# Will this change to a Trainium2 kernel pass its check?

The kernel runs 3 model parts in a row (qwen306, citri, f5) on the 8 cores of one Trainium2 chip. It is written with Tile and Bass and kept as a source tree under src/, which a build step joins into one file. The check builds it, runs it in the instruction-level simulator with the race detector on, and compares the outputs with a reference. The source before the change passes.

## The change

~~~diff
--- a/src/common/stream.py
+++ b/src/common/stream.py
@@ -1,10 +1,22 @@
 from src.common.arena import BF16, P, RING
 from src.common.order import Section
 SEMS = 12
+PIECE = 2048
+UNDERWAY = 3
 class Item:
     def __init__(self, name, cols, parts):
         self.name, self.cols, self.parts = name, cols, parts
         self.at = self.t = self.sem = self.mark = self.section = self.freed = None
+def pieces(item):
+    for view, src in item.parts:
+        out = view(item.t)
+        if len(out.shape) < 3:
+            yield out, src
+            continue
+        step = max(1, PIECE // (2 * out.shape[2]))
+        for k0 in range(0, out.shape[1], step):
+            k1 = min(k0 + step, out.shape[1])
+            yield out[:, k0:k1, :], src[:, k0:k1, :]
 class Stream:
     def __init__(self, kit):
         self.kit = kit
@@ -26,6 +38,7 @@
         with Section(self.kit, f"stream_{last}") as s:
             self.pump(s, last)
     def pump(self, s, last, engine=None):
+        underway = []
         while self.issued < len(self.order):
             item = self.order[self.issued]
             self.issued += 1
@@ -33,8 +46,11 @@
                 assert before.freed, f"{item.name} would overwrite {before.name}, still in use"
                 if before.freed[0] is s:
                     s.sp.need(before.freed[1])
-            for view, src in item.parts:
-                item.mark = s.dma(item.sem, view(item.t), src, engine)
+            for out, src in pieces(item):
+                if engine is None:
+                    s.sp.need(*underway[:-UNDERWAY + 1][-1:])
+                item.mark = s.dma(item.sem, out, src, engine)
+                underway.append(item.mark)
             item.section = s
             s.ends_at(item.mark, item.t)
             if item.name == last:
~~~

## Review

The diff lets Stream.pump cut parts of three dimensions into pieces and, where no engine is given, adds a wait on an earlier piece through s.sp.need. In src/common/stream.py from the diff, which semaphore does each item get, how is it shared, and where does the pump stop?

~~~text
$ cat -n src/common/stream.py | sed -n '1,70p'
1	from src.common.arena import BF16, P, RING
2	from src.common.order import Section
3	SEMS = 12
4	class Item:
5	    def __init__(self, name, cols, parts):
6	        self.name, self.cols, self.parts = name, cols, parts
7	        self.at = self.t = self.sem = self.mark = self.section = self.freed = None
8	class Stream:
9	    def __init__(self, kit):
10	        self.kit = kit
11	        self.sems = [kit.tc.alloc_semaphore(f"ring{i}") for i in range(SEMS)]
12	        self.items, self.order, self.issued, self.head = {}, [], 0, 0
13	    def plan(self, loads, elsewhere={}):
14	        for name, cols, parts in loads:
15	            self.items[name] = item = Item(name, cols, parts)
16	            item.at, item.sem = elsewhere.get(name), self.sems[len(self.order) % SEMS]
17	            if item.at is None:
18	                item.at = self.head if self.head + 2 * cols <= RING else 0
19	                self.head = item.at + (2 * cols + 31) // 32 * 32
20	            item.t = self.kit.arena.at(f"w_{name}", [P, cols], BF16, item.at)
21	            self.order.append(item)
22	    def overwritten(self, item):
23	        end = item.at + 2 * item.cols
24	        return [o for o in self.order[: self.order.index(item)] if o.at < end and item.at < o.at + 2 * o.cols]
25	    def fill(self, last):
26	        with Section(self.kit, f"stream_{last}") as s:
27	            self.pump(s, last)
28	    def pump(self, s, last, engine=None):
29	        while self.issued < len(self.order):
30	            item = self.order[self.issued]
31	            self.issued += 1
32	            for before in self.overwritten(item):
33	                assert before.freed, f"{item.name} would overwrite {before.name}, still in use"
34	                if before.freed[0] is s:
35	                    s.sp.need(before.freed[1])
36	            for view, src in item.parts:
37	                item.mark = s.dma(item.sem, view(item.t), src, engine)
38	            item.section = s
39	            s.ends_at(item.mark, item.t)
40	            if item.name == last:
41	                return item
42	    def use(self, s, name):
43	        item = self.items[name]
44	        assert item.section is not None, f"{name} is not loaded yet"
45	        return item, (item.mark if item.section is s else None)
46	    def free(self, s, name, mark):
47	        self.items[name].freed = (s, mark)
48	        s.ends_at(mark, self.items[name].t)
~~~

Lines 11, 16 and 29-41 show twelve semaphores assigned in plan order modulo SEMS, and a pump that stops after the item named last. The Section import on line 2 leads to src/common/order.py. What do need, dma and ends_at do there, and how is a mark's count computed?

~~~text
$ cat -n src/common/order.py | sed -n '1,80p'
1	from typing import NamedTuple
2	class Mark(NamedTuple):
3	    lane: object
4	    n: int
5	class Lane:
6	    def __init__(self, engine, sem):
7	        self.engine, self.sem, self.n, self.seen = engine, sem, 0, {}
8	    def __call__(self, inst):
9	        inst.then_inc(self.sem, 1)
10	        self.n += 1
11	        return Mark(self, self.n)
12	    def need(self, *marks):
13	        for m in marks:
14	            if m is not None and self.seen.get(m.lane, 0) < m.n:
15	                self.engine.wait_ge(m.lane.sem, m.n)
16	                self.seen[m.lane] = m.n
17	class Section:
18	    def __init__(self, kit, name):
19	        self.kit, self.name, nc = kit, name, kit.nc
20	        self.pe = Lane(nc.tensor, kit.sems["pe"])
21	        self.act = Lane(nc.scalar, kit.sems["act"])
22	        self.dve = Lane(nc.vector, kit.sems["dve"])
23	        self.pool = Lane(nc.gpsimd, kit.sems["pool"])
24	        self.sp = Lane(nc.sync, kit.sems["sp"])
25	        self.dmas, self.ends, self.done = {}, {}, {}
26	    def __enter__(self):
27	        self.guard = self.kit.tc.tile_critical(name=self.name, done=self.done)
28	        self.guard.__enter__()
29	        return self
30	    def dma(self, sem, out, in_, engine=None):
31	        lane = self.dmas.setdefault(id(sem), Lane(None, sem))
32	        (engine or self.kit.nc.sync).dma_start(out=out, in_=in_).then_inc(sem, 16)
33	        lane.n += 16
34	        return Mark(lane, lane.n)
35	    def ends_at(self, mark, *tensors):
36	        for t in tensors:
37	            self.ends[id(t)] = (t, mark)
38	    def __exit__(self, *exc):
39	        if exc[0] is None:
40	            for t, mark in self.ends.values():
41	                self.done.setdefault((mark.lane.sem, mark.n), []).append(t[:])
42	            for lane in (self.pe, self.act, self.dve, self.pool, self.sp, *self.dmas.values()):
43	                if lane.n:
44	                    self.done.setdefault((lane.sem, lane.n), [])
45	        return self.guard.__exit__(*exc)
~~~

Lines 30-34 add 16 per transfer on one lane per semaphore, and need waits for a threshold in between. Hazards: that threshold met by a later piece's increments, wrong slices of a part, SP blocked, reuse of ring bytes. Where are pump, fill and plan called, and with which engine?

~~~text
$ grep -rnE '\.pump\(|\.fill\(|\.plan\(|Stream\(|stream\.free|stream\.use|def loads|\.sems\b' src
src/citri/mix.py:87:        items = [k.stream.use(s, f"cup{b}{g}") for g in range(3)]
src/citri/mix.py:112:            k.stream.free(s, f"cup{b}{j}", up[j])
src/citri/mix.py:142:        downs = [k.stream.use(s, f"cdown{b}{j}") for j in range(3)]
src/citri/mix.py:187:            k.stream.free(s, f"cdown{b}{j}", y[-1])
src/citri/gate.py:42:            k.stream.pump(s, fill)
src/citri/gate.py:47:        w, _ = k.stream.use(s, f"cse{b}")
src/citri/gate.py:77:        k.stream.free(s, f"cse{b}", last)
src/citri/plan.py:42:def loads(ins):
src/schedule.py:28:    k.stream.plan([*qplan.loads(k.ins), *blocks[0], *mod])
src/schedule.py:29:    k.stream.plan(blocks[1], cplan.PLACES)
src/schedule.py:30:    k.stream.plan(rest, fplan.PLACES)
src/schedule.py:42:    k.stream.fill("up2")
src/schedule.py:53:        k.stream.fill("cse1")
src/qwen306/start.py:11:        k.stream.pump(s, "wq")
src/qwen306/start.py:12:        k.stream.pump(s, "wv", nc.scalar)
src/qwen306/start.py:26:    k.stream.fill("wo3")
src/qwen306/mlp.py:21:            item, loaded = k.stream.use(s, f"{w}{j}")
src/qwen306/mlp.py:47:            k.stream.pump(s, fill)
src/qwen306/mlp.py:53:    item = [k.stream.use(s, f"down{j}") for j in range(GROUPS)]
src/qwen306/plan.py:56:def loads(ins):
src/qwen306/attention.py:54:            k.stream.pump(s, fill)
src/qwen306/late.py:21:        item, loaded = k.stream.use(s, f"{name}{g}")
src/qwen306/late.py:26:        k.stream.free(s, f"{name}{g}", m)
src/qwen306/late.py:45:        items = [k.stream.use(s, f"down{j}")[0].t for j in range(HT // 4)]
src/qwen306/late.py:51:            k.stream.free(s, f"down{j}", m)
src/qwen306/qkv.py:15:        self.w, self.scaled = {n: k.stream.use(s, f"w{n}")[0].t for n, _, _ in QKV}, {}
src/qwen306/qkv.py:153:            self.k.stream.free(s, f"w{name}", self.pe_q[7])
src/qwen306/oproj.py:23:    need = [k.stream.use(s, f"wo{j}") for j in range(4)]
src/qwen306/oproj.py:45:        k.stream.free(s, f"wo{j}", heads)
src/common/kit.py:11:        self.sems = {n: tc.alloc_semaphore(f"lane_{n}") for n in LANES}
src/common/kit.py:15:        self.stream = Stream(self)
src/common/stream.py:11:        self.sems = [kit.tc.alloc_semaphore(f"ring{i}") for i in range(SEMS)]
src/common/stream.py:16:            item.at, item.sem = elsewhere.get(name), self.sems[len(self.order) % SEMS]
src/common/stream.py:27:            self.pump(s, last)
src/common/order.py:20:        self.pe = Lane(nc.tensor, kit.sems["pe"])
src/common/order.py:21:        self.act = Lane(nc.scalar, kit.sems["act"])
src/common/order.py:22:        self.dve = Lane(nc.vector, kit.sems["dve"])
src/common/order.py:23:        self.pool = Lane(nc.gpsimd, kit.sems["pool"])
src/common/order.py:24:        self.sp = Lane(nc.sync, kit.sems["sp"])
src/common/exchange.py:13:        inc = sum(self.cc.remote_dma_broadcast_einops(out, src, remote_sem=self.cc.sems[sem], rearrange=pattern) for out, src in pairs)
(64 lines in all)
~~~

Pump runs on the default engine in gate.py:42, mlp.py:47, attention.py:54 and start.py:11, and with nc.scalar in start.py:12. The threshold hazard rests on how a transfer raises its semaphore. Which lines of docs say whether the 16 increments of a transfer arrive together and whether transfers of one queue finish in order?

~~~text
$ grep -rnE '(then_inc|increment|semaphore).*(DMA|dma|16|race)|(DMA|dma).*(increment|semaphore|order|out of order|FIFO|in flight)|race detector' docs
(library or docs, not printed)
~~~

The list of callers names src/qwen306/plan.py:56 as one place where parts are defined, and start.py:11 as a pump that loads wq on the default engine. Do the views of the parts have three dimensions, and are pieces of 2048 bytes more than three for an item?

~~~text
$ cat -n src/qwen306/plan.py | sed -n '20,80p'
20	    "junk": (28672, [P, 2, 384], BF16),
21	    "stat": (45056, [P, 128], F32),
22	    "qkT": (45568, [P, 3, 1024], BF16),
23	    "V": (30208, [P, 8, 130], BF16),
24	    "mix": (34816, [P, 2, 256], BF16),
25	    "peak": (36416, [P, 16], F32),
26	    "rinv": (36480, [P, 16], F32),
27	    **{f"prob{i}": (4096 * i, [P, 2, 1024], BF16) for i in range(2)},
28	    "probT": (8192, [P, 2, 2048], BF16),
29	    "wsq": (53760, [P, 2048], BF16),
30	    "wsk": (64000, [P, 1024], BF16),
31	    "wsv": (18432, [P, 1024], BF16),
32	    **{f"mix{side}{half}": (at, [P, 8, 2, 64], BF16)
33	       for side, half, at in (("S", "A", 53760), ("S", "B", 55808), ("R", "A", 57856), ("R", "B", 59904))},
34	    "xo": (61952, [P, 1024], BF16),
35	    "xoT": (64000, [P, 8, 128], BF16),
36	    "x2T": (0, [P, 8, 128], F32),
37	    "sqT": (16384, [P, 8, 128], BF16),
38	    "h2T": (18432, [P, 8, 128], BF16),
39	    "hidO": (20480, [P, 12, EARLY], BF16),
40	    "hidP": (4096, [P, 12, EARLY], BF16),
41	    "h2P": (8576, [P, 8, EARLY], BF16),
42	    "h2S": (14720, [P, 8, EARLY], BF16),
43	    **{f"part{side}{i}": (at + 1920 * i, [P, (6, 2)[i], EARLY], F32) for side, at in (("S", 10624), ("R", 70144)) for i in range(2)},
44	    "sil": (36864, [P, 2, 4 * EARLY], F32),
45	    "h2L": (22880, [P, 2, 8, LATE], BF16),
46	    "hidL": (24416, [P, 12, 2 * LATE], BF16),
47	    "silL0": (26720, [P, 8 * LATE], F32),
48	    "silL1": (28256, [P, 8 * LATE], F32),
49	    "xL": (6656, [P, 8, LATE], F32),
50	    "partSL": (49152, [P, 8, LATE], F32),
51	    "partRL": (50688, [P, 8, LATE], F32),
52	    "rb": (30720, [P, 128], F32),
53	    "y0T": (31232, [P, 8, 128], BF16),
54	}
55	IN_RING = {f"y0all{i}": (at, [P, 8, c1 - c0], BF16) for i, (at, (c0, c1)) in enumerate(zip((40960, 47104, 53248), PIECES))}
56	def loads(ins):
57	    def cut(k):
58	        return lambda t: t[:].rearrange("p (k n) -> p k n", k=k)
59	    def rows(w):
60	        return w.rearrange("(k p) n -> p k n", p=P)
61	    out = [(f"w{w}", 8 * n, [(cut(8), ins[f"qwen306_w_{w}"].rearrange("(p k) n -> p k n", k=8))]) for w, _, n in QKV]
62	    for j in range(4):
63	        out.append((f"wo{j}", 4096, [(cut(4), rows(ins["qwen306_w_o"][512 * j : 512 * (j + 1), :]))]))
64	    for j in range(GROUPS):
65	        for w in ("gate", "up"):
66	            out.append((f"{w}{j}", 4096, [(cut(8), rows(ins[f"qwen306_w_{w}"][:, 512 * j : 512 * (j + 1)]))]))
67	    for j in range(GROUPS):
68	        out.append((f"down{j}", 4096, [(cut(4), rows(ins["qwen306_w_down"][512 * j : 512 * (j + 1), :]))]))
69	    return out
~~~

Lines 58-61 and 63 show parts of three dimensions: cut(4) on 4096 columns gives 1024 columns, or 2048 bytes, per k, so step is 1 and wo0 makes four pieces on one semaphore. The grep in docs pointed to lines 131-152 of docs/trainium-docs/engines/05-dma-engines.md. Do they order pieces on one SP ring, or leave a partial count ambiguous?

~~~text
$ cat -n docs/trainium-docs/engines/05-dma-engines.md | sed -n '129,156p'
(library or docs, not printed)
~~~

The threshold hazard also rests on the rule that the race detector applies to a wait that lies below the total of a shared semaphore. Which lines of lib/concourse hold the check for a semaphore met by several increments in flight?

~~~text
$ grep -rnE '[Ss]emaphore ?[Rr]ace|[Rr]ace ?[Dd]etect|sem_race|ambiguous' lib/concourse
(library or docs, not printed)
~~~

Line 131 puts an increment behind the earlier writes of its own SDMA engine, and line 152 states that, with two transfers in flight on one semaphore, the later one can fill the earlier one's threshold. The grep pointed to race_detector.pyi:42 and 112. Does the stub describe when SemaphoreRace is raised, and is one ring treated as ordered?

~~~text
$ cat -n lib/concourse/race_detector.pyi | sed -n '1,72p'
(library or docs, not printed)
~~~

The previous lines left open how the detector itself treats increments. In race_detector.pyi from the class at line 112, which the grep named, which methods take a wait, an increment or a DMA queue, and do they state an order among transfers of one queue?

~~~text
$ cat -n lib/concourse/race_detector.pyi | sed -n '112,190p'
(library or docs, not printed)
~~~

The stub names SemaphoreRace and, at line 125, a ring-prefix proof, but does not state when a wait is refused. Line 152 says that a threshold can be met too early when two transfers in flight use the same semaphore. Which lines of docs tie two transfers in flight on one semaphore to an error of the detector?

~~~text
$ grep -rnE 'SemaphoreRace|[Ss]emaphore race|(race detector|simulator|CoreSim).{0,200}(in flight|one semaphore|same semaphore|intermediate)|(in flight|one semaphore|same semaphore).{0,200}(race detector|simulator|CoreSim)' docs
(nothing)
~~~

The rule of the detector is not yet shown by the stub. Do the Python or stub lines under lib/concourse state how a wait on a semaphore with unordered increments is reported, and under which exception?

~~~text
$ grep -rnE 'SemaphoreRace|other increments|increments? .{0,60}(in flight|not ordered|unordered|concurrent)|prove_dma_ring_prefix|one DMA in flight' lib/concourse
(library or docs, not printed)
~~~

The two greps showed no rule for when SemaphoreRace is raised; what stands is line 152 of 05-dma-engines.md. start.py:11 and start.py:26 were named as the callers. Is wo3 filled without an engine, so that wo0's four pieces meet the SP wait, and what stands behind the wq and wv pumps?

~~~text
$ cat -n src/qwen306/start.py | sed -n '1,50p'
1	from src.common.order import Section
2	from src.f5.setup import load as f5_load
3	def start(k):
4	    nc, ins, q, c = k.nc, k.ins, k.q, k.consts
5	    x = ins["qwen306_x"]
6	    load_x = lambda s, i: s.dma(k.loads[i], q[f"xin{i}"][:], x[128 * i : 128 * (i + 1), :])
7	    with Section(k, "qwen_start") as s:
8	        c.build(s)
9	        ga = s.dma(k.loads[9], q["ga16"][:], ins["qwen306_g_a"].rearrange("(p k) -> p k", k=8), nc.scalar)
10	        xin = [load_x(s, 0)]
11	        k.stream.pump(s, "wq")
12	        k.stream.pump(s, "wv", nc.scalar)
13	        c.load_rows(s, k.loads[8], {n: ins[f"qwen306_{n}"] for n in ("g_qn", "g_kn", "g_m")}, 0, nc.scalar)
14	        nc.scalar.preload_act_table_set("natural_log_exp_and_others")
15	        xin += [load_x(s, i) for i in range(1, 4)]
16	        load = lambda sem, out, src: s.dma(k.loads[sem], out, src.rearrange("(i p) f -> p i f", p=128))
17	        cs, sn = load(10, q["cos"][:], ins["qwen306_cos"]), load(11, q["sin"][:], ins["qwen306_sin"])
18	        xin += [load_x(s, i) for i in range(4, 8)]
19	        for i in range(8):
20	            s.ends_at(xin[i], q[f"xin{i}"])
21	        s.ends_at(cs, q["cos"])
22	        s.ends_at(sn, q["sin"])
23	        s.dve.need(ga)
24	        m = s.dve(nc.vector.tensor_copy(q["ga"][:], q["ga16"][:]))
25	        s.ends_at(m, q["ga"], q["ga16"])
26	    k.stream.fill("wo3")
27	def vectors(k):
28	    ins, c = k.ins, k.consts
29	    with Section(k, "vectors") as s:
30	        vec = lambda b, names: {f"{n}{b}": ins[f"citri_{n}{b}"] for n in names}
31	        c.load_rows(s, k.loads[0], {n: v for b in (0, 1) for n, v in vec(b, ("taps", "g_a", "b_a", "b_down", "b_ex", "ls")).items()}, 1)
32	        f5 = {f"f5_{n}": ins[f"f5_{n}"] for n in ("cond", "b_mod", "b_q", "b_k", "b_v", "b_o", "b_up", "b_down")}
33	        f5_load(k, s)
34	        c.load_rows(s, k.loads[1], {**vec(0, ("b_up", "b_sq")), **vec(1, ("b_up", "b_sq")), **f5}, 2)
~~~

start.py:26 fills up to wo3 without an engine, so wo0's pieces do meet the SP wait; behind the wq pump stand the wv pump on nc.scalar and SP loads in lines 15-18. The threshold hazard likely fires, on order.py:30-34 and line 152 of 05-dma-engines.md. The citri and f5 parts and ring reuse between sections were not opened. Which result does the check give for the changed kernel?

## Verdict

1. The change splits a part with three dimensions along k. plan.py:58 and 63 give wo0 four slices of 1024 columns; at 2 bytes each that is 2048 bytes, so step is 1 and wo0 has four pieces. All four use the one item.sem set in stream.py:16.
2. Before, pump issued each part on item.sem without a wait between; readers took the item's last mark, the total.
3. Now underway[:-2][-1:] is the third-last mark. Ahead of piece 4, SP waits for piece 1's mark, 16, through order.py:12-16. Pieces 2 and 3 have been issued on the same semaphore, with marks 32 and 48 (order.py:30-34), and SP has not waited for piece 1 before issuing them.
4. The main risk is that wait. Lines 147-152 of 05-dma-engines.md: SDMA engines finish independently, and increments of a later transfer can fill an earlier threshold. Line 131 puts an increment behind the earlier writes of its own SDMA engine. So different increments can meet the wait for 16; start.py:26 reaches it on SP. The detector's own rule was not seen, so its report is likely.
5. Deadlock: the wait names a transfer issued earlier on SP, and nothing read makes that transfer wait for SP; likely no cycle.
6. Slices: plan.py:58-61 cuts out and src alike along k. Other parts stay open.
7. Ring reuse: the freed wait of stream.py:32-35 still precedes the pieces; reuse across sections was not opened, and stays open with less weight.

Forecast: semaphore race.

## The check

~~~text
tile_stack_qwen306_citri_f5.py: 34 modules, 2118 lines
E   concourse.bass_interp.WorkerRaceCondition: Worker process crashed during simulation: 1 (exit code 1), 2 (exit code 1), 3 (exit code 1), 4 (exit code 1), 5 (exit code 1), 6 (exit code 1), 7 (exit code 1), 8 (exit code 1)
E   Worker 1 raised bass_rust.SemaphoreRace: SP (I-375) waits for semaphore $121 ring3 >= 16, which can be met by SP (I-371) (incremented it to 16) and also by SP (I-373) (incremented it to 48): on hardware the wait may pass after either.
E   (The other workers' errors are in this exception's `raised`, and on stderr.)
1 failed
~~~

## Finding the cause

The check answered with a SemaphoreRace: SP I-375 waits for ring3 at 16, which I-371 and I-373 can both meet. For a cure that waits for an item's total it is open how sections count a shared semaphore and whether it is cleared between them. Where does tile.py define tile_critical and its done argument, and treat its semaphores?

~~~text
$ grep -rnE 'tile_critical|\bdone\b|alloc_semaphore|sem_clear|clear.{0,30}semaphore|semaphore.{0,40}(clear|zero|reset)' lib/concourse/tile.py
(library or docs, not printed)
~~~

The message names ring3 alone. Other workers may have raised on other semaphores or instructions. Which semaphores and instructions does check.log print for them?

~~~text
$ grep -rnE 'SemaphoreRace|Race|Error' check.log
29:bass_rust.SemaphoreRace: SP (I-375) waits for semaphore $121 ring3 >= 16, which can be met by SP (I-371) (incremented it to 16) and also by SP (I-373) (incremented it to 48): on hardware the wait may pass after either.
43:bass_rust.SemaphoreRace: SP (I-375) waits for semaphore $121 ring3 >= 16, which can be met by SP (I-371) (incremented it to 16) and also by SP (I-373) (incremented it to 48): on hardware the wait may pass after either.
57:bass_rust.SemaphoreRace: SP (I-375) waits for semaphore $121 ring3 >= 16, which can be met by SP (I-371) (incremented it to 16) and also by SP (I-373) (incremented it to 48): on hardware the wait may pass after either.
71:bass_rust.SemaphoreRace: SP (I-375) waits for semaphore $121 ring3 >= 16, which can be met by SP (I-371) (incremented it to 16) and also by SP (I-373) (incremented it to 48): on hardware the wait may pass after either.
85:bass_rust.SemaphoreRace: SP (I-375) waits for semaphore $121 ring3 >= 16, which can be met by SP (I-371) (incremented it to 16) and also by SP (I-373) (incremented it to 48): on hardware the wait may pass after either.
99:bass_rust.SemaphoreRace: SP (I-375) waits for semaphore $121 ring3 >= 16, which can be met by SP (I-371) (incremented it to 16) and also by SP (I-373) (incremented it to 48): on hardware the wait may pass after either.
113:bass_rust.SemaphoreRace: SP (I-375) waits for semaphore $121 ring3 >= 16, which can be met by SP (I-371) (incremented it to 16) and also by SP (I-373) (incremented it to 48): on hardware the wait may pass after either.
127:bass_rust.SemaphoreRace: SP (I-375) waits for semaphore $121 ring3 >= 16, which can be met by SP (I-371) (incremented it to 16) and also by SP (I-373) (incremented it to 48): on hardware the wait may pass after either.
141:E   concourse.bass_interp.WorkerRaceCondition: Worker process crashed during simulation: 1 (exit code 1), 2 (exit code 1), 3 (exit code 1), 4 (exit code 1), 5 (exit code 1), 6 (exit code 1), 7 (exit code 1), 8 (exit code 1)
142:E   Worker 1 raised bass_rust.SemaphoreRace: SP (I-375) waits for semaphore $121 ring3 >= 16, which can be met by SP (I-371) (incremented it to 16) and also by SP (I-373) (incremented it to 48): on hardware the wait may pass after either.
~~~

The first item with ring3 is the fourth in plan order by stream.py:16. Which lines of src define QKV, whose length sets how many items stand ahead of wo0?

~~~text
$ grep -rnE '^(QKV|RING|GROUPS|PIECES|PLACES)\b|QKV =|parts\b|cut\(|rows\(|lambda t:' src
src/citri/mix.py:15:    x.all_gather((k.t["parts"][:], k.t["part"][:], "R p f -> S p R f"))
src/citri/output.py:7:def own_rows(k, s):
src/citri/output.py:9:    qwen = late.rows(k, s, 0, 64, 1)
src/citri/output.py:17:def rows(k):
src/citri/gate.py:44:        total = m = s.dve(nc.vector.tensor_reduce(out=t["pool"][:], in_=t["parts"][:].rearrange("p r f -> p f r"), axis=AX.X, op=ALU.add))
src/citri/gate.py:81:        s.ends_at(total, t["parts"])
src/citri/plan.py:30:    "parts": (21024, [P, 8, 6], F32),
src/citri/plan.py:41:PLACES = {"cup10": WORK + 36864, "cup11": WORK + 43008, "cup12": 40960, "cdown10": 47104, "cse1": 53248, "cdown11": 114688, "cdown12": 120832}
src/citri/plan.py:43:    def cut(k):
src/citri/plan.py:44:        return lambda t: t[:, 0:3072].rearrange("p (k n) -> p k n", k=k)
src/citri/plan.py:45:    def rows(w):
src/citri/plan.py:49:            yield f"cup{b}{j}", 3072, [(cut(6), rows(ins[f"citri_w_up{b}"][:, 512 * j : 512 * (j + 1)]))]
src/citri/plan.py:51:            yield f"cdown{b}{j}", 3072, [(cut(4), rows(ins[f"citri_w_down{b}"][512 * j : 512 * (j + 1), :]))]
src/citri/plan.py:53:            (lambda t: t[:, 0:576].rearrange("p (k n) -> p k n", k=6), rows(ins[f"citri_w_sq{b}"])),
src/citri/plan.py:54:            (lambda t: t[0:96, 576:1344], ins[f"citri_w_ex{b}"][:, :]),
src/schedule.py:58:    with exchange(k, t["parts"][:], mod[0], sems=2) as x:
src/schedule.py:64:    with exchange(k, t["parts"][:], *(out for out, _, _ in entry), sems=3) as x:
src/schedule.py:70:        f5_attention.norm(k, lambda s: citri_output.own_rows(k, s), "fup3")
src/schedule.py:73:    f, q, rows = k.f, k.q, (qwen_output.rows(k, 0, 64), citri_output.rows(k))
src/schedule.py:81:    parts, rows = [(f[f"y2all{i}"][:], f[f"y2all{i}"][:, 0]) for i in range(PARTS)], qwen_output.rows(k, 64, 128)
src/schedule.py:82:    with exchange(k, *(out[:, 1:] for out, _ in (*parts, *rows)), stream="out", sems=PARTS + 1) as x:
src/schedule.py:83:        x.enter_zero(*(out[:, 1:] for out, _ in (*parts, *rows)))
src/schedule.py:89:        x.to_zero(*([part] for part in parts), entered=True)
src/qwen306/config.py:6:GROUPS = HID // 512
src/qwen306/config.py:13:PIECES = (0, 384), (384, 768), (768, 1024)
src/qwen306/output.py:3:def rows(k, lo, hi):
src/qwen306/start.py:13:        c.load_rows(s, k.loads[8], {n: ins[f"qwen306_{n}"] for n in ("g_qn", "g_kn", "g_m")}, 0, nc.scalar)
src/qwen306/start.py:31:        c.load_rows(s, k.loads[0], {n: v for b in (0, 1) for n, v in vec(b, ("taps", "g_a", "b_a", "b_down", "b_ex", "ls")).items()}, 1)
src/qwen306/start.py:34:        c.load_rows(s, k.loads[1], {**vec(0, ("b_up", "b_sq")), **vec(1, ("b_up", "b_sq")), **f5}, 2)
src/qwen306/plan.py:3:QKV = (("q", 0, 256), ("k", 256, 128), ("v", 384, 128))
src/qwen306/plan.py:57:    def cut(k):
src/qwen306/plan.py:58:        return lambda t: t[:].rearrange("p (k n) -> p k n", k=k)
src/qwen306/plan.py:59:    def rows(w):
src/qwen306/plan.py:61:    out = [(f"w{w}", 8 * n, [(cut(8), ins[f"qwen306_w_{w}"].rearrange("(p k) n -> p k n", k=8))]) for w, _, n in QKV]
src/qwen306/plan.py:63:        out.append((f"wo{j}", 4096, [(cut(4), rows(ins["qwen306_w_o"][512 * j : 512 * (j + 1), :]))]))
src/qwen306/plan.py:66:            out.append((f"{w}{j}", 4096, [(cut(8), rows(ins[f"qwen306_w_{w}"][:, 512 * j : 512 * (j + 1)]))]))
src/qwen306/plan.py:68:        out.append((f"down{j}", 4096, [(cut(4), rows(ins["qwen306_w_down"][512 * j : 512 * (j + 1), :]))]))
src/qwen306/attention.py:41:            self.a = a = Attention(k, s, [i + 1 for i in ORDER], q, self.scores, self.collect, self.room, lambda u: u < 2 * EARLY or 7 in x.ev_r, lambda t: t in (LAST, LAST + 1), lambda kt: (x.ev_q[kt], x.ones), lambda: (a.exp[2 * EARLY - 1],))
src/qwen306/late.py:62:def rows(k, s, lo, hi, bank, ready=None):
src/qwen306/late.py:80:        rows(k, s, 64, 128, 6, m)()
(67 lines in all)
~~~

check.log prints the same ring3 wait for the 8 workers, and QKV's widths (plan.py:3) make wo0 the first item with four pieces. The grep in tile.py did not show where tile_critical takes done. Which lines of docs describe it, its semaphores and their clearing at a section's end?

~~~text
$ grep -rnE 'done=|tile_critical.{0,120}(clear|done|semaphore)|(clear|semaphore).{0,120}(tile_critical|critical section|section'"'"'s end)' docs
(library or docs, not printed)
~~~

The definition of tile_critical was not among the printed lines of tile.py. Where under lib/concourse is it defined, and where does its code take done?

~~~text
$ grep -rnE 'def tile_critical|done: .*dict|done=' lib/concourse
(library or docs, not printed)
~~~

The grep pointed to docs/trainium-docs/programming-models/02-tile.md lines 118-160 for tile_critical and done. A cap by items makes SP wait on a ring semaphore whose value counts from the section's entry. Do those lines say how a section treats waits on a semaphore it shares with an earlier section, and when it is cleared?

~~~text
$ cat -n docs/trainium-docs/programming-models/02-tile.md | sed -n '116,166p'
(library or docs, not printed)
~~~

The grep showed src/schedule.py:28-30, which plan the stream, and lines 42 and 53, which fill it. Filling order decides whether two items of one section can share a semaphore under SEMS = 12. Which fills stand in src/schedule.py?

~~~text
$ cat -n src/schedule.py | sed -n '18,78p'
18	from src.qwen306 import plan as qplan
19	from src.qwen306.attention import Woven
20	from src.qwen306.oproj import own_x
21	from src.qwen306.start import start, vectors
22	def plans(k):
23	    plan = k.arena.plan
24	    k.q = plan(qplan.TABLE, "q") | plan(qplan.IN_RING, "q", 0)
25	    k.t = plan(cplan.TABLE, "c") | plan(cplan.IN_RING, "c", 0)
26	    k.f = plan(fplan.TABLE, "f") | plan(fplan.KEPT, "f", KEEP)
27	    blocks, (mod, rest) = cplan.loads(k.ins), fplan.loads(k.ins)
28	    k.stream.plan([*qplan.loads(k.ins), *blocks[0], *mod])
29	    k.stream.plan(blocks[1], cplan.PLACES)
30	    k.stream.plan(rest, fplan.PLACES)
31	    k.late = late.Late(k)
32	def run(k):
33	    plans(k)
34	    qwen(k)
35	    citri(k)
36	    f5(k)
37	def qwen(k):
38	    q = k.q
39	    start(k)
40	    k.rank(SP, ACT)
41	    own_x(k)
42	    k.stream.fill("up2")
43	    vectors(k)
44	    with exchange(k, q["mixRB"][:], q["mixRA"][:], sems=2) as x:
45	        Woven(k).run("cup01")
46	        for sem, half in enumerate("BA"):
47	            x.all_to_all([tuple(q[f"mix{side}{half}"][:].rearrange("p r h t -> p r (h t)") for side in "RS")], "R p S f -> S p R f", sem=sem)
48	    k.rank(DVE)
49	    qmlp.own_pass(k)
50	    with exchange(k, q["partR0"][:], q["partR1"][:], k.t["eA"][:], sems=3) as x:
51	        qmlp.partner_pass(k, x)
52	        qmlp.finish(k)
53	        k.stream.fill("cse1")
54	        halo.gather(k, x, 2)
55	def citri(k):
56	    t, f = k.t, k.f
57	    mod = (f["mod"][:].rearrange("p (r f) -> p r f", r=8), f["modS"][:], "R p f -> S p R f")
58	    with exchange(k, t["parts"][:], mod[0], sems=2) as x:
59	        block(k, 0)
60	        sums(k, x)
61	        x.all_gather(mod, sem=1)
62	    gate(k, 0, "fwo1")
63	    entry = [(f["hA"][:].rearrange("p r k t -> p r (k t)"), f["hS"][:].rearrange("p k t -> p (k t)"), "R p f -> S p R f"), (f["rsA"][:], f["rsS"][:], "R p f -> S p R f")]
64	    with exchange(k, t["parts"][:], *(out for out, _, _ in entry), sems=3) as x:
65	        block(k, 1)
66	        sums(k, x)
67	        gate(k, 1, None, lambda s: setup.prepare(k, s), lambda s, i, ready: setup.mean(k, s, i, ready))
68	        f5_attention.centre(k)
69	        x.gather_each(entry[0], sem=1)
70	        f5_attention.norm(k, lambda s: citri_output.own_rows(k, s), "fup3")
71	        x.gather_each(entry[1], sem=2, wait=True)
72	def f5(k):
73	    f, q, rows = k.f, k.q, (qwen_output.rows(k, 0, 64), citri_output.rows(k))
74	    with exchange(k, f["mA"][:], q["partRL"][:], *(out[:, 1:] for move in rows for out, _ in move), sems=5) as x:
75	        x.to_partner((q["partRL"][:], q["partSL"][:]), sem=4)
76	        x.to_zero(*rows, sem=1, after=3)
77	        f5_attention.qkv(k)
78	        f5_attention.attention(k)
~~~

Lines 137-157 of 02-tile.md say, for a section with done=, that its values count from its entry, that Tile raises the body's waits on a listed semaphore by that semaphore's entry count, and that it holds increments back until the earlier section's count is full. schedule.py:42 and 53 show two fills, without a count of items. An SP wait for an item's total thus needs no clear. Does the check pass when the cap counts items?

The message names SP I-375 waiting for ring3 >= 16, which I-371 and I-373 can both meet. By stream.py:16 and plan.py:61-64, the first item on ring3 is wo0, the fourth planned item, cut into four pieces. The added line s.sp.need(*underway[:-UNDERWAY + 1][-1:]) waits before piece 4 for piece 1's mark, 16, while pieces 2 and 3, with marks 32 and 48, are already issued on the same semaphore. Their increments can fill the count before piece 1 has landed. A wait for a mark that is the last one issued on its semaphore so far is likely unambiguous. Counting whole items gives that: consecutive items take different semaphores of the twelve, and the wait for the third-last item names its total. Transfers stay cut into pieces; at most three items are underway on SP in one pump.

~~~diff
--- a/src/common/stream.py
+++ b/src/common/stream.py
@@ -46,11 +46,11 @@
                 assert before.freed, f"{item.name} would overwrite {before.name}, still in use"
                 if before.freed[0] is s:
                     s.sp.need(before.freed[1])
+            if engine is None:
+                s.sp.need(*underway[:-UNDERWAY + 1][-1:])
             for out, src in pieces(item):
-                if engine is None:
-                    s.sp.need(*underway[:-UNDERWAY + 1][-1:])
                 item.mark = s.dma(item.sem, out, src, engine)
-                underway.append(item.mark)
+            underway.append(item.mark)
             item.section = s
             s.ends_at(item.mark, item.t)
             if item.name == last:
~~~

The check likely passes. Ahead of an item SP waits for the total of the item three places before it, on a semaphore with no later increment issued, so the ring3 report should vanish. A remaining risk is a reader's wait within one section that an item twelve places later can meet.

~~~text
tile_stack_qwen306_citri_f5.py: 34 modules, 2118 lines
Relative error of output 0 in the simulator: 3.097e-03
Relative error of output 1 in the simulator: 3.607e-03
Relative error of output 2 in the simulator: 4.467e-03
1 passed
~~~

The fix was run again with one part left out at a time (lines of the changed kernel):
- src/common/stream.py:49: not needed, the check passes without it.
- src/common/stream.py:50: not needed, the check passes without it.
- src/common/stream.py:53: needed, the last part left.

What is left of the fix, which passes:

~~~diff
--- a/src/common/stream.py
+++ b/src/common/stream.py
@@ -50,7 +50,7 @@
                 if engine is None:
                     s.sp.need(*underway[:-UNDERWAY + 1][-1:])
                 item.mark = s.dma(item.sem, out, src, engine)
-                underway.append(item.mark)
+            underway.append(item.mark)
             item.section = s
             s.ends_at(item.mark, item.t)
             if item.name == last:
~~~

## Why

In src/common/stream.py, plan gives each item one ring semaphore. The change cuts wo0, which takes ring3, into four pieces on it, and before piece 4 SP waits for piece 1's mark, 16, with pieces 2 and 3 already issued. The check reported a SemaphoreRace: SP I-375's wait for ring3 >= 16 can be met by I-371, which incremented it to 16, and also by I-373, which incremented it to 48.

With underway.append(item.mark) moved out of the piece loop, so that only each item's last mark enters underway, the check passed. Moving the wait itself proved not needed.

To carry away: in these runs SP's wait for the mark of an item's first piece, with later pieces already issued on the same semaphore, failed, while waits for an item's last mark held.

Read before the verdict: src/common/stream.py:1-70, src/common/order.py:1-80, src/qwen306/plan.py:20-80, docs/trainium-docs/engines/05-dma-engines.md:129-156, lib/concourse/race_detector.pyi:1-72, lib/concourse/race_detector.pyi:112-190, src/qwen306/start.py:1-50.
